# Will this change to a Trainium2 kernel pass its check?

The kernel runs 3 model parts in a row (gpt2xl, stablelm, starcoder3) on the 8 cores of one Trainium2 chip. It is written with Tile and Bass and kept as a source tree under src/, which a build step joins into one file. The check builds it, runs it in the instruction-level simulator with the race detector on, and compares the outputs with a reference. The source before the change passes.

## The change

~~~diff
--- a/src/common/exchange.py
+++ b/src/common/exchange.py
@@ -26,7 +26,7 @@
                               dma_engine_mask=peer.peer_dma_mask)
             else:
                 cc.wait_entry_barrier(synchronizes=[out])
-                cc.wait_inc(sem, sum(p.peer_dma_mask.bit_count() for p in peers), acquire=[out])
+                cc.wait_inc(sem, sum(p.peer_dma_mask.bit_count() for p in peers), acquire=[out[1:8]])
         m.nc.sync.dma_start(out[0], src)
 def opened(m, outs, sems):
     return m.tc.collective(replica_groups=CHIP, sems=sems, shared_outs=outs)
--- a/src/gpt2xl/exchanges.py
+++ b/src/gpt2xl/exchanges.py
@@ -5,7 +5,7 @@
         hi = lo + 16 * (blocks[1] - blocks[0])
         x.scatter(m.mixown[lo:hi, :, :], m.mix[half][:, blocks[0]:blocks[1], :], "R (S a) i f -> S (i a) R f")
 def gather_h2(m, x):
-    for dst, src in zip(m.h2T, (m.h2own[:, 0, 0:c.CUT], m.h2own[:, 0, c.CUT:], m.h2own[:, 1])):
+    for dst, src in zip(m.h2T, (m.h2own[:, 1, 0:c.CUT], m.h2own[:, 1, c.CUT:], m.h2own[:, 0])):
         x.gather(dst.rearrange("p r k t -> p r (k t)"), src.rearrange("p k t -> p (k t)"), "R p f -> S p R f")
 def scatter_part(m, x, b):
     x.scatter(m.recv[b], m.part[b % 2], "R (S a) n -> S (R a) n")
--- a/src/gpt2xl/plan.py
+++ b/src/gpt2xl/plan.py
@@ -3,9 +3,9 @@
 def place(m):
     p = m.arena.place
     m.hT = [p(f"hT{h}", "D", h * 9984, [128, c.KT, c.HALF]) for h in range(2)]
-    tiles = ((0, c.CUT), (5376, c.KT - c.CUT), (9984, c.KT))
+    tiles = ((9984, c.CUT), (15360, c.KT - c.CUT), (0, c.KT))
     m.h2T = [p(f"h2T{i}", "D", at, [128, 8, n, 48]) for i, (at, n) in enumerate(tiles)]
-    m.recv = [p(f"recv{b}", "D", b * 3200, [128, c.D]) for b in range(c.BLOCKS)]
+    m.recv = [p(f"recv{b}", "D", at, [128, c.D]) for b, at in enumerate((9984, 13184, 0, 3200, 6400, 9600))]
     m.wqk = [p(f"wqk{i}", "E", 3328 * i, [128, c.KT, 128]) for i in range(3)]
     m.wv = p("wv", "E", 9984, [128, c.KT, 192])
     m.w24 = p("w24", "E", 14976, [128, c.KT, 192])
--- a/src/gpt2xl/up.py
+++ b/src/gpt2xl/up.py
@@ -2,7 +2,7 @@
 from src.gpt2xl import config as c
 ACT = mybir.ActivationFunctionType
 def tokens(m, half, k):
-    if half:
+    if not half:
         return m.h2T[2][:, :, k, :]
     return m.h2T[0][:, :, k, :] if k < c.CUT else m.h2T[1][:, :, k - c.CUT, :]
 def leave(m, s, half, f, bank, read):
@@ -13,12 +13,12 @@
     mark = m.act.tick(m.nc.scalar.activation(dst, src, ACT.Gelu_apprx_tanh, bias=m.cols1[:, 56 + f:57 + f]))
     bank.freed = (mark,)
     s.last(m.act, bank.f32, hid, m.cols1)
-def run(m, s, half, banks, after_first=None):
-    for group in ((0, 1, 2, 3), (4, 5, 6)) if not half else [(f,) for f in range(c.FT)]:
+def run(m, s, half, banks, groups, after_first=None):
+    for group in groups:
         marks = {}
         for ks in (range(c.CUT), range(c.CUT, c.KT)):
             for f in group:
-                bank = banks[(c.FT * half + f) % len(banks)]
+                bank = banks[f % len(banks)]
                 w = m.wup[:, :, 128 * f:128 * f + 128] if f < 6 else m.wup6
                 if not ks[0]:
                     m.pe.wait(*bank.freed)
@@ -26,10 +26,10 @@
                     inst = m.nc.tensor.matmul(bank.f32[:, 0:c.HALF], w[:, k, :], tokens(m, half, k), start=k == 0, stop=k == c.KT - 1)
                 marks[f] = m.pe.tick(inst)
                 s.last(m.pe, bank.f32, m.wup if f < 6 else m.wup6)
-            s.last(m.pe, *(m.h2T[2:] if half else m.h2T[0:1 + (ks[0] > 0)]))
+            s.last(m.pe, *(m.h2T[0:1 + (ks[0] > 0)] if half else m.h2T[2:]))
             if after_first and ks[0]:
                 after_first(marks[group[0]])
                 after_first = None
         for f in group:
-            leave(m, s, half, f, banks[(c.FT * half + f) % len(banks)], marks[f])
+            leave(m, s, half, f, banks[f % len(banks)], marks[f])
 
--- a/src/schedule.py
+++ b/src/schedule.py
@@ -59,11 +59,9 @@
     def loads_of_the_next(mark):
         weights(m, s, [(m.wd2, "stablelm_w_down")], mark)
         hidden2.up_weights(m, s)
-        keys3.load(m, s, m.V3, "v_past")
-    with section(m, "up0") as s:
-        up.run(m, s, 0, m.bank[0:4], loads_of_the_next)
+        down2.load_selectors(m, s)
     with section(m, "up1") as s:
-        up.run(m, s, 1, m.bank[0:4])
+        up.run(m, s, 1, m.bank[0:4], ((0, 1, 2, 3), (4, 5, 6)), loads_of_the_next)
 def block(m, x, b, banks, before=None):
     with section(m, f"down{b}") as s:
         if before:
@@ -72,81 +70,90 @@
     exchanges.scatter_part(m, x, b)
 def gpt2xl_down(m, x):
     low, high = m.bank[0:4], m.bank[4:8]
-    block(m, x, 0, high, lambda s: project3.load(m, s))
-    block(m, x, 1, low, lambda s: down2.load_selectors(m, s))
-    block(m, x, 2, high)
-    centred = {}
-    def sums(s):
+    block(m, x, 0, high)
+    block(m, x, 1, low)
+    with section(m, "up0") as s:
+        up.run(m, s, 0, high, [(f,) for f in range(4)])
         mark = finish.run(m, s, (0, 1), low, c2.STATS, enter2.statistics(m, s))
-        centred[0] = enter2.centre(m, s, mark)
-    block(m, x, 3, low, sums)
-    with section(m, "turn2") as s:
-        enter2.turn(m, s, centred[0], m.bank[0])
+        centred = enter2.centre(m, s, mark)
+        up.run(m, s, 0, high, [(f,) for f in range(4, 7)])
+        enter2.turn(m, s, centred, low[0])
     enter2.gather(m, x)
     exchanges.send_y0(m, x)
-    block(m, x, 4, high, lambda s: project3.key_value_weights(m, s))
-    block(m, x, 5, low)
 def ahead(m, x):
+    low, high = m.bank[0:4], m.bank[4:8]
+    block(m, x, 5, high)
+    block(m, x, 2, low, lambda s: project3.load(m, s))
     with section(m, "ahead") as s:
+        ready = ahead2.hidden(m, s, m.bank[4:7])
+        first = ahead2.down(m, s, 0, (m.bank[7], m.bank[0]), ready)
+        second = ahead2.down(m, s, 1, m.bank[1:3], ready)
+        first(s)
+    enter3.gather_parts(m, x, 0)
+    with section(m, "ahead_b") as s:
+        second(s)
+    enter3.gather_parts(m, x, 1)
+    block(m, x, 3, high, lambda s: enter3.selectors(m, s))
+    block(m, x, 4, low)
+    m.todo.add(hidden2.units(m, m.bank[5:8]) + down2.units(m, (m.bank[7], m.bank[5], m.bank[6])))
+def starcoder3_enter(m, x):
+    with section(m, "rows3") as s:
+        mark = enter3.sums(m, s, m.bank[4])
         weights(m, s, [(m.wo3, "starcoder3_w_o")])
+        m.todo.fill(s)
+        mark = enter3.spread(m, s, mark, m.bank[0])
+        m.todo.fill(s)
+        mark = enter3.centre(m, s, mark, m.bank[0])
+        h3 = enter3.turn(m, s, mark, m.bank[1])
         wide = lambda name: m.ins["starcoder3_" + name][None, :].partition_broadcast(24)
         m.stream.load(s, m.b3w, [(m.b3w[:, a:a + n], wide(name)) for a, name, n in ((0, "b_q", 384), (384, "b_k", 32), (416, "b_v", 32))])
-        ready = ahead2.hidden(m, s, m.bank[4:7])
-        ahead2.down(m, s, 0, (m.bank[7], m.bank[0]), ready)
-    enter3.gather_parts(m, x, 0)
-    with section(m, "ahead_b") as s:
-        ahead2.down(m, s, 1, m.bank[1:3], ready)
-    enter3.gather_parts(m, x, 1)
-    m.todo.add(hidden2.units(m, m.bank[5:8]) + down2.units(m, (m.bank[7], m.bank[5], m.bank[6])))
+        project3.run(m, s, h3, m.bank[2])
+def starcoder3_wait(m, x):
+    project3.scatter(m, x)
+    down2.scatter_a(m, x)
     with section(m, "finish_b") as s:
+        m.todo.fill(s, 2)
+        finish.run(m, s, (2, 3, 4, 5), m.bank[0:4], c1.CHUNKS)
         m.todo.fill(s, 3)
-        finish.run(m, s, (2, 3, 4, 5), m.bank[0:4], c1.CHUNKS)
-        enter3.selectors(m, s)
-        m.todo.fill(s, 4)
-def starcoder3_enter(m, x):
-    down2.scatter_a(m, x)
     exchanges.gather_rest(m, x)
-    with section(m, "rows3") as s:
-        mark = enter3.sums(m, s, m.bank[4])
-        enter3.own_columns(m, s, mark)
+    exchanges.store_y0(m)
+    with section(m, "own3") as s:
+        enter3.own_columns(m, s)
         m.stream.load(s, m.bo3w, [(m.bo3w, m.ins["starcoder3_b_o"][None, :].partition_broadcast(24))])
-        m.todo.fill(s)
-        mark = enter3.centre(m, s, enter3.spread(m, s, mark, m.bank[0]), m.bank[0])
-        m.todo.fill(s)
-        project3.run(m, s, enter3.turn(m, s, mark, m.bank[1]), m.bank[2])
-    project3.scatter(m, x)
-    exchanges.store_y0(m)
-    with section(m, "wait3") as s:
-        m.todo.fill(s, 6)
-        m.todo.flush(s)
-    assert not m.todo.units
-    for n in range(2):
-        down2.scatter_b(m, x, n)
+        m.todo.fill(s, 3)
 def starcoder3_attend(m, x):
     past, new = m.bank[1:3], m.bank[3]
     with section(m, "scores3") as s:
+        turned = rotary3.key(m, s)
+        views, marks = scores3.past_scores(m, s, rotary3.query(m, s, m.bank[0]), past)
+        m.todo.fill(s)
+        new_mark = scores3.new_scores(m, s, rotary3.key_columns(m, s, m.bank[4], turned), new)
+        m.todo.flush(s)
         m.act.tick(m.nc.scalar.activation(m.warm, m.minus_half, mybir.ActivationFunctionType.Exp))
         s.last(m.act, m.warm, m.minus_half)
-        turned = rotary3.key(m, s)
-        views, marks = scores3.past_scores(m, s, rotary3.query(m, s, m.bank[0]), past)
-        new_mark = scores3.new_scores(m, s, rotary3.key_columns(m, s, m.bank[4], turned), new)
-        m.sp.wait(new_mark)
+        keys3.load(m, s, m.V3, "v_past", new_mark)
     exchanges.store_rest(m)
     with section(m, "values3") as s:
         mark = scores3.minus_max(m, s, views, marks, new_mark, new, past, m.bank[0])
+        m.todo.fill(s)
         marks = scores3.exponentials(m, s, views, mark, new, past)
-        values3.run(m, s, marks, m.bank[4], m.bank[5])
+        m.todo.fill(s, 3)
+        values3.run(m, s, marks, m.bank[4], m.bank[0])
+        m.todo.flush(s)
     values3.gather(m, x)
-    with section(m, "finish2") as s:
-        down2.finish(m, s, m.bank[0])
+    for n in range(2):
+        down2.scatter_b(m, x, n)
+    with section(m, "warm3") as s:
         warm.keep(m, s, m.bank[7], 8)
-    down2.send(m, x)
 def starcoder3_leave(m, x):
     with section(m, "output3") as s:
         output3.run(m, s, m.bank[6])
     output3.gather(m, x)
+    with section(m, "finish2") as s:
+        down2.finish(m, s, m.bank[0])
+    down2.send(m, x)
+    output3.store(m)
     down2.store(m)
-    output3.store(m)
 def phase(m, sems, outs, *stages):
     with exchange.opened(m, outs, sems) as cc:
         x = exchange.Phase(m, cc)
@@ -163,6 +170,7 @@
     phase(m, 5, [m.mixown, m.K24, m.V24], gpt2xl_attention)
     phase(m, 3, m.h2T, gpt2xl_middle)
     gpt2xl_up(m)
-    phase(m, 13, [*m.recv, m.h1T, m.y0all, m.p16, m.p8], gpt2xl_down, ahead)
-    phase(m, 12, [m.recvA, m.recvB, m.q72, m.kn, m.vn, m.mixall, m.y0rest, m.y1a, m.y1b, m.y2], starcoder3_enter, starcoder3_attend, starcoder3_leave)
+    phase(m, 5, [*m.recv[0:2], m.h1T, m.y0all], gpt2xl_down)
+    phase(m, 8, [*m.recv[2:6], m.p16, m.p8], ahead, starcoder3_enter)
+    phase(m, 12, [m.recvA, m.recvB, m.q72, m.kn, m.vn, m.mixall, m.y0rest, m.y1a, m.y1b, m.y2], starcoder3_wait, starcoder3_attend, starcoder3_leave)
 
--- a/src/stablelm/ahead.py
+++ b/src/stablelm/ahead.py
@@ -34,6 +34,8 @@
     chains = [[(m.hidA[0:c.frows(f), f, :], m.wd2[0:c.frows(f), f, a:a + 512], 0) for f in range(c.FT)] + residual(m, slice(0, 64), a)
               for a in (1024 * n, 1024 * n + 512)]
     outs, mark = gemm.beside(m, s, c.NA, 512, banks, chains, ready[0], later={3: ready[1]})
-    for g, line in enumerate((m.dve, m.act)):
-        flip.copied(m, s, line, m.partA[n][:, 512 * g:512 * g + 512], outs[g], mark, banks[g])
+    def follow(s):
+        for g, line in enumerate((m.dve, m.act)):
+            flip.copied(m, s, line, m.partA[n][:, 512 * g:512 * g + 512], outs[g], mark, banks[g])
+    return follow
 
--- a/src/stablelm/enter.py
+++ b/src/stablelm/enter.py
@@ -24,10 +24,10 @@
     mark = m.pe.tick(inst)
     s.last(m.pe, m.xhatl, m.ident, bank.f32)
     gain, bias = (m.cols2[:, a:a + 16].unsqueeze(2).to_broadcast([128, 16, 16]) for a in (0, 16))
-    m.dve.wait(mark)
     for j in range(2):
         part = ps.rearrange("p (k j a) -> p j k a", k=16, j=2)[:, j]
-        tmp = m.gained[:, j, :].rearrange("p (k a) -> p k a", k=16)
+        tmp = m.gained.rearrange("p (k a) -> p k a", k=16)
+        m.dve.wait(mark)
         mark = m.dve.tick(nc.vector.tensor_tensor(tmp, part, gain, ALU.mult))
         m.dve.wait(mark)
         mark = m.dve.tick(nc.vector.tensor_tensor(m.h1own[j], tmp, bias, ALU.add))
--- a/src/stablelm/plan.py
+++ b/src/stablelm/plan.py
@@ -7,14 +7,14 @@
     m.wgu = p("wgu", "C", 40960, [128, c.KT, 128])
     m.wd2 = p("wd2", "A", 0, [128, c.FT, c.D])
     m.sel = p("sel", "G", 14976, [96, c.NA + c.NB])
-    m.xhatl = p("xhatl", "D", 2048, [96, c.D])
-    m.gained = p("gained", "D", 0, [128, 2, 256], F32)
+    m.xhatl = p("xhatl", "E", 8192, [96, c.D])
+    m.gained = p("gained", "E", 12288, [128, 256], F32)
     m.h1own = [p(f"h1own{j}", "G", 13952 + 512 * j, [128, c.KT, 16]) for j in range(2)]
-    m.h1T = p("h1T", "F", 11136, [128, 16, 256])
-    m.siluA = p("siluA", "F", 3072, [128, c.FT, c.NA], F32)
+    m.h1T = p("h1T", "E", 0, [128, 16, 256])
+    m.siluA = p("siluA", "F", 11136, [128, c.FT, c.NA], F32)
     m.hidA = p("hidA", "B", 41504, [128, c.FT, c.NA])
     m.partA = [p(f"partA{n}", "F", 2048 * n, [64, c.D // 2]) for n in range(2)]
-    m.recvA = p("recvA", "F", 4736, [64, c.D])
+    m.recvA = p("recvA", "F", 12672, [64, c.D])
     m.hid2 = p("hid2", "G", 0, [128, c.FT, c.NB])
     m.silu = [p(f"silu{i}", "G", 1536 + 512 * i, [128, c.NB], F32) for i in range(2)]
     m.part2 = [p(f"part2{n}", "B", 2048 * n, [128, 1024]) for n in range(2)]
--- a/src/starcoder3/enter.py
+++ b/src/starcoder3/enter.py
@@ -7,10 +7,10 @@
     x.gather(m.p16[:, 1024 * n:1024 * n + 1024], m.partA[n][1:33:2, :], "R p n -> S (R p) n")
     x.gather(m.p8[64 * n:64 * n + 64, :], m.partA[n][33:49:2, :], "R p n -> S (R p) n")
 def selectors(m, s):
-    src = m.ident.rearrange("p (g t) -> p g t", g=4).unsqueeze(2).to_broadcast([128, 4, 4, 32])
-    mark = m.dve.tick(m.nc.vector.tensor_copy(m.spread.rearrange("p g (h t) -> p g h t", h=4), src))
-    s.last(m.dve, m.spread, m.ident)
-    return mark
+    for n, to in enumerate(m.spread):
+        src = m.ident[:, 64 * n:64 * n + 64].rearrange("p (g t) -> p g t", g=2).unsqueeze(2).to_broadcast([128, 2, 4, 32])
+        m.dve.tick(m.nc.vector.tensor_copy(to.rearrange("p g (h t) -> p g h t", h=4), src))
+    s.last(m.dve, *m.spread, m.ident)
 def sums(m, s, bank):
     m.pe.wait(*bank.freed)
     for g in range(4):
@@ -37,9 +37,9 @@
     at = 0
     for g, n in enumerate((2, 2, 1, 1)):
         out, src = bank.f32[:, at:at + 6 * n].rearrange("p (i n) -> p i n", n=6), m.st3.unsqueeze(1).to_broadcast([128, n, 6])
-        inst, at = m.nc.tensor.matmul(out, m.spread[:, g, :], src, start=not g, stop=False, skip_group_check=True), at + 6 * n
+        inst, at = m.nc.tensor.matmul(out, m.spread[g // 2][:, g % 2, :], src, start=not g, stop=False, skip_group_check=True), at + 6 * n
     mark = m.pe.tick(inst)
-    s.last(m.pe, m.spread, m.st3, bank.f32)
+    s.last(m.pe, *m.spread, m.st3, bank.f32)
     return mark
 def centre(m, s, mark, bank):
     m.dve.wait(mark)
@@ -48,8 +48,8 @@
     s.last(m.dve, m.mv3, bank.f32)
     root, _ = norm.scales(m, s, m.mv3, c.EPS, mark, bias=False)
     return norm.centred(m, s, m.dve, m.xhat3, m.x3, m.mv3, root)
-def own_columns(m, s, ready):
-    whole = m.stream.load(s, m.x3w, [(m.x3w[:, 512 * g:512 * g + 512], m.x3[c.tokens(g % 4), :]) for g in range(6)], ready, reads=(m.x3,))
+def own_columns(m, s):
+    whole = m.stream.load(s, m.x3w, [(m.x3w[:, 512 * g:512 * g + 512], m.x3[c.tokens(g % 4), :]) for g in range(6)], reads=(m.x3,))
     m.stream.load(s, m.x3own, [(m.x3own, m.x3w[:, bass.ds(m.pid * 384, 384)])], whole, reads=(m.x3w,))
 def turn(m, s, ready, bank):
     nc = m.nc
--- a/src/starcoder3/plan.py
+++ b/src/starcoder3/plan.py
@@ -6,10 +6,10 @@
     m.Kn = p("Kn", "E", 0, [128, c.PAIRS, c.NJ, 128])
     m.V3 = p("V3", "E", 0, [128, c.PAIRS, c.NJ, 128])
     m.w3 = p("w3", "B", 0, [128, c.KT, 448])
-    m.w3s = p("w3s", "F", 0, [128, 2, c.KT, 32])
+    m.w3s = p("w3s", "E", 13312, [128, 2, c.KT, 32])
     m.b3w = p("b3w", "B", 42272, [24, 448])
-    m.p16 = p("p16", "D", 0, [128, c.DIN])
-    m.p8 = p("p8", "D", 4096, [128, c.DIN // 2])
+    m.p16 = p("p16", "D", 12800, [128, c.DIN])
+    m.p8 = p("p8", "D", 16896, [128, c.DIN // 2])
     m.wo3 = p("wo3", "B", 21504, [128, c.KT, 384])
     m.gb3 = p("gb3", "K", 1408, [128, 12, 4])
     m.stage3 = p("stage3", "H", 1024, [12, 512])
@@ -19,41 +19,41 @@
 def enter(m, p):
     m.x3w = m.nc.dram_tensor("x3w", [c.T, c.D], BF16)[:, :]
     m.arena.whole[m.x3w.tensor.name] = m.x3w
+    m.x3 = p("x3", "D", 12800, [128, 512])
+    m.xhat3 = p("xhat3", "D", 13824, [128, 512])
+    m.gained3 = p("gained3", "D", 14848, [128, c.KT, 24], F32)
+    m.h3T = p("h3T", "D", 17152, [128, c.KT, 24])
+    m.spread = [p("spread0", "G", 13952, [128, 2, 128], F32), p("spread1", "D", 18944, [128, 2, 128], F32)]
+    m.st3 = p("st3", "K", 1952, [128, 6], F32)
+    m.mv3 = p("mv3", "K", 2272, [128, 4], F32)
+    m.q3 = p("q3", "B", 0, [24, 448], F32)
+    m.q3low = p("q3low", "B", 1792, [24, 448], F32)
+def attention(m, p):
+    m.q72 = p("q72", "F", 16768, [72, 128], F32)
+    m.kn = p("kn", "F", 17280, [3, 256], F32)
+    m.vn = p("vn", "F", 18304, [3, 256], F32)
+    m.mixall = p("mixall", "B", 39936, [128, 8, 72])
+    m.y2 = p("y2", "E", 0, [24, 8, 384])
+    m.y3low = p("y3low", "H", 3712, [24, 384], F32)
     m.y3 = p("y3", "D", 0, [24, 384])
     m.x3own = p("x3own", "D", 1024, [24, 384])
-    m.gained3 = p("gained3", "D", 4096, [128, c.KT, 24], F32)
-    m.x3 = p("x3", "D", 16640, [128, 512])
-    m.xhat3 = p("xhat3", "D", 17664, [128, 512])
-    m.spread = p("spread", "D", 10496, [128, 4, 128], F32)
-    m.st3 = p("st3", "K", 1952, [128, 6], F32)
-    m.mv3 = p("mv3", "K", 2272, [128, 4], F32)
-    m.h3T = p("h3T", "B", 39936, [128, c.KT, 24])
-    m.q3 = p("q3", "D", 8192, [24, 448], F32)
-    m.q3low = p("q3low", "H", 3712, [24, 448], F32)
-def attention(m, p):
-    m.y2 = p("y2", "E", 0, [24, 8, 384])
-    m.y3low = p("y3low", "H", 3712, [24, 384], F32)
-    m.mixc = p("mixc", "D", 18432, [128, 24, 24])
-    m.q72 = p("q72", "H", 0, [72, 128], F32)
-    m.kn = p("kn", "H", 512, [3, 256], F32)
-    m.vn = p("vn", "H", 1536, [3, 256], F32)
-    m.mixall = p("mixall", "H", 2560, [128, 8, 72])
-    m.vnb = p("vnb", "D", 12544, [3, 256])
-    m.turn = [p(f"turn{i}", "D", 13056 + 512 * i, [72, 128], F32) for i in range(2)]
+    m.turn = [p(f"turn{i}", "D", 6912 + 512 * i, [72, 128], F32) for i in range(2)]
     m.turn += [p(f"turn{i}", "D", i * 1024, [3, 256], F32) for i in (2, 3)]
-    m.qr = p("qr", "D", 14080, [72, 128])
-    m.kr = p("kr", "D", 14336, [3, 256])
-    m.qT3 = p("qT3", "D", 14848, [128, 72])
-    m.kT3 = p("kT3", "D", 15008, [128, 2, 3])
-    m.mx3 = [p(f"mx3{i}", "D", 15040 + 160 * i, [128, 72]) for i in range(3)]
-    m.snb = p("snb", "D", 15520, [3, 72])
-    m.diag = p("diag", "D", 15680, [72, 72])
-    m.neg72 = p("neg72", "D", 15840, [72, 1], F32)
-    m.bo3w = p("bo3w", "D", 15872, [24, 384])
-    m.P3 = p("P3", "D", 6400, [128, c.NJ, c.NS])
-    m.pnew = p("pnew", "D", 8000, [3, 72])
-    m.mixT3 = p("mixT3", "D", 9984, [128, 72])
-    m.rs = p("rs", "D", 10144, [128, 72], F32)
+    m.P3 = p("P3", "D", 4096, [128, c.NJ, c.NS])
+    m.pnew = p("pnew", "D", 5696, [3, 72])
+    m.mixT3 = p("mixT3", "D", 5856, [128, 72])
+    m.rs = p("rs", "D", 6016, [128, 72], F32)
+    m.vnb = p("vnb", "D", 6400, [3, 256])
+    m.qr = p("qr", "D", 7936, [72, 128])
+    m.kr = p("kr", "D", 9984, [3, 256])
+    m.qT3 = p("qT3", "D", 10496, [128, 72])
+    m.kT3 = p("kT3", "D", 10656, [128, 2, 3])
+    m.mx3 = [p(f"mx3{i}", "D", 10688 + 160 * i, [128, 72]) for i in range(3)]
+    m.snb = p("snb", "D", 11168, [3, 72])
+    m.diag = p("diag", "D", 11328, [72, 72])
+    m.neg72 = p("neg72", "D", 11488, [72, 1], F32)
+    m.bo3w = p("bo3w", "D", 11520, [24, 384])
+    m.mixc = p("mixc", "D", 14848, [128, 24, 24])
     m.cosb = p("cosb", "K", 3040, [72, 64])
     m.sinb = p("sinb", "K", 3168, [72, 64])
     m.ss = p("ss", "K", 3296, [72, 2, 64], F32)
--- a/src/starcoder3/project.py
+++ b/src/starcoder3/project.py
@@ -2,11 +2,12 @@
 from src.starcoder3 import config as c
 def load(m, s):
     short = [m.ins["starcoder3_" + n].rearrange("(g p j) n -> p g (j n)", g=6, j=4) for n in ("w_k", "w_v")]
-    m.stream.load(s, m.w3s, [(m.w3s[:, i].rearrange("p (g j) n -> p g (j n)", j=4), w) for i, w in enumerate(short)])
+    ready = m.stream.load(s, m.w3s, [(m.w3s[:, i].rearrange("p (g j) n -> p g (j n)", j=4), w) for i, w in enumerate(short)])
     w_q = m.ins["starcoder3_w_q"].rearrange("(g p j) n -> p g j n", g=6, j=4)
     m.stream.load(s, m.w3, [(m.w3[:, 4 * g:4 * g + 4, 0:384], w_q[:, g]) for g in range(6)])
-def key_value_weights(m, s):
-    m.pool.settle()
+    key_value_weights(m, s, ready)
+def key_value_weights(m, s, ready):
+    m.pool.wait(ready)
     for i in range(2):
         m.pool.tick(m.nc.gpsimd.tensor_copy(m.w3[:, :, 384 + 32 * i:416 + 32 * i], m.w3s[:, i]))
     s.last(m.pool, m.w3, m.w3s)
~~~

## Review

The diff narrows the acquire of the rank-0 branch in src/common/exchange.py to out[1:8] and splits one phase in src/schedule.py into two with semaphore counts 5 and 8. Which ranks write which slice of out, on which semaphore does wait_inc count, and how does a phase open and close?

~~~text
$ cat -n src/common/exchange.py | sed -n '1,60p'
1	from concourse import mybir
2	from concourse.replica_groups import get_cc_xor_peer_info
3	CHIP = [list(range(8))]
4	class Phase:
5	    def __init__(self, m, cc):
6	        self.m, self.cc, self.used = m, cc, 0
7	    def slot(self):
8	        self.used += 1
9	        return self.cc.sems[self.used - 1]
10	    def gather(self, out, src, pattern, **sizes):
11	        sem = self.slot()
12	        inc = self.cc.remote_dma_broadcast_einops(out, src, remote_sem=sem, repeat=pattern, sizes=sizes)
13	        self.cc.wait_inc(sem, inc, acquire=[out])
14	    def scatter(self, out, src, pattern, **sizes):
15	        sem = self.slot()
16	        inc = self.cc.remote_dma_broadcast_einops(out, src, remote_sem=sem, rearrange=pattern, sizes=sizes)
17	        self.cc.wait_inc(sem, inc, acquire=[out])
18	    def to_rank0(self, out, src):
19	        cc, sem, m = self.cc, self.slot(), self.m
20	        peers = [get_cc_xor_peer_info(rank, rank) for rank in range(1, 8)]
21	        for arm in m.tc.SwitchCoreId([mybir.EngineType.Pool], n=256):
22	            rank = arm.logical % 8
23	            if rank:
24	                peer = get_cc_xor_peer_info(arm.logical, rank, node_id_4=arm.node_id_4)
25	                cc.remote_dma(out[rank], src, remote_sem=sem, pid=peer.peer_pid, routing_id=peer.peer_routing_id,
26	                              dma_engine_mask=peer.peer_dma_mask)
27	            else:
28	                cc.wait_entry_barrier(synchronizes=[out])
29	                cc.wait_inc(sem, sum(p.peer_dma_mask.bit_count() for p in peers), acquire=[out])
30	        m.nc.sync.dma_start(out[0], src)
31	def opened(m, outs, sems):
32	    return m.tc.collective(replica_groups=CHIP, sems=sems, shared_outs=outs)
~~~

Ranks 1 to 7 write out[rank] remotely and rank 0 waits for the seven peers; out[0] comes from the sync DMA at line 30, and phase entry and exit lie behind m.tc.collective, which these lines do not show. In src/schedule.py, which sections, loads and collectives run in what order up to the down blocks?

~~~text
$ cat -n src/schedule.py | sed -n '1,80p'
1	from concourse import mybir
2	from src.common import consts, exchange, warm
3	from src.common.lines import section
4	from src.common.stream import tiled
5	from src.gpt2xl import attention, down, exchanges, finish, front, head24, loads, norm2, pads, project, up, vectors
6	from src.gpt2xl import config as c1
7	from src.stablelm import ahead as ahead2
8	from src.stablelm import config as c2
9	from src.stablelm import down as down2
10	from src.stablelm import enter as enter2
11	from src.stablelm import hidden as hidden2
12	from src.starcoder3 import constants as constants3
13	from src.starcoder3 import enter as enter3
14	from src.starcoder3 import keys as keys3
15	from src.starcoder3 import output as output3
16	from src.starcoder3 import project as project3
17	from src.starcoder3 import rotary as rotary3
18	from src.starcoder3 import scores as scores3
19	from src.starcoder3 import values as values3
20	def weights(m, s, names, *after):
21	    for dst, name in names:
22	        m.stream.load(s, dst, tiled(dst, m.ins[name]), *after)
23	def prologue(m):
24	    front.start(m)
25	    vectors.first(m)
26	    consts.make(m)
27	    scratch = m.mixT.rearrange("p k t -> p (k t)")
28	    consts.pick(m, scratch[:, 0:128].rearrange("p (r a) -> p r a", r=8))
29	    constants3.pick8(m, scratch[:, 128:192].rearrange("p (r a) -> p r a", r=8))
30	    constants3.make(m)
31	    pads.first(m)
32	def gpt2xl_attention(m, x):
33	    head24.gather(m, x)
34	    state = ({}, {}, {})
35	    attention.run_a(m, state)
36	    exchanges.scatter_mix(m, x, 0)
37	    attention.run_b(m, state)
38	    exchanges.scatter_mix(m, x, 1)
39	    with section(m, "own") as s:
40	        project.residual(m, s)
41	        constants3.signed_sine(m, s)
42	    with section(m, "b_down") as s:
43	        loads.bias_down(m, s)
44	    with section(m, "head24") as s:
45	        head24.attend(m, s, m.bank[0:5])
46	def gpt2xl_middle(m, x):
47	    with section(m, "project") as s:
48	        mixT = project.turned(m, s, m.bank[0:2])
49	        keys3.load(m, s, m.Kn, "k_past", m.pe.mark())
50	        hidden2.gate_weights(m, s)
51	        pads.repeated(m, s)
52	        mark = project.multiply(m, s, mixT, m.bank[2:6])
53	        norm2.run(m, s, mark, m.bank[6:8] + m.bank[0:2])
54	    exchanges.gather_h2(m, x)
55	    with section(m, "keys") as s:
56	        norm2.with_bias(m, s)
57	        keys3.turn(m, s, m.bank[2:6])
58	def gpt2xl_up(m):
59	    def loads_of_the_next(mark):
60	        weights(m, s, [(m.wd2, "stablelm_w_down")], mark)
61	        hidden2.up_weights(m, s)
62	        keys3.load(m, s, m.V3, "v_past")
63	    with section(m, "up0") as s:
64	        up.run(m, s, 0, m.bank[0:4], loads_of_the_next)
65	    with section(m, "up1") as s:
66	        up.run(m, s, 1, m.bank[0:4])
67	def block(m, x, b, banks, before=None):
68	    with section(m, f"down{b}") as s:
69	        if before:
70	            before(s)
71	        down.run(m, s, b, banks)
72	    exchanges.scatter_part(m, x, b)
73	def gpt2xl_down(m, x):
74	    low, high = m.bank[0:4], m.bank[4:8]
75	    block(m, x, 0, high, lambda s: project3.load(m, s))
76	    block(m, x, 1, low, lambda s: down2.load_selectors(m, s))
77	    block(m, x, 2, high)
78	    centred = {}
79	    def sums(s):
80	        mark = finish.run(m, s, (0, 1), low, c2.STATS, enter2.statistics(m, s))
~~~

The lines show gpt2xl_up loading wd2, up-weights and V3 behind up0's mark, and down blocks following; lines past 80 remain for the diff itself to give. The diff's key_value_weights now waits on the value returned by m.stream.load, with src.common.stream imported at line 4 of schedule.py. What does load return, on which queue does it run, and what do after and reads order?

~~~text
$ cat -n src/common/stream.py | sed -n '1,40p'
1	from src.common.lines import Line
2	RING = 8
3	class Stream:
4	    def __init__(self, m):
5	        self.m, self.n = m, 0
6	        self.slots = [Line(m, f"load{i}", None, step=16) for i in range(RING)]
7	        m.lines += self.slots
8	    def load(self, s, dst, parts, *after, reads=(), by=None):
9	        slot, line = self.slots[self.n % RING], by or self.m.sp
10	        self.n += 1
11	        if slot.n:
12	            line.wait(slot.mark())
13	        line.wait(*after)
14	        for to, src in parts:
15	            mark = slot.tick(line.e.dma_start(to, src))
16	        s.last(slot, dst, *reads)
17	        return mark
18	def tiled(dst, src):
19	    n, rest = divmod(src.shape[0], 128)
20	    parts = [(dst[:, 0:n, :], src[0:n * 128, :].rearrange("(k p) n -> p k n", p=128))]
21	    return parts + ([(dst[0:rest, n, :], src[n * 128:, :])] if rest else [])
~~~

load returns the mark of its last part on a ring slot; the issuing line waits for the slot's earlier load and for after, while s.last records the final access of dst and reads. Since these lines call Line.mark, tick, wait and s.last from src.common.lines, how are waits emitted, and what does a section's opening order for its tiles?

~~~text
$ cat -n src/common/lines.py | sed -n '1,80p'
1	from contextlib import contextmanager
2	class Line:
3	    def __init__(self, m, name, engine, step=1):
4	        self.name, self.e, self.sem, self.step = name, engine, m.tc.alloc_semaphore("line_" + name), step
5	        self.n, self.seen, self.part = 0, {}, None
6	    def tick(self, inst):
7	        inst.then_inc(self.sem, self.step)
8	        self.n += self.step
9	        return self, self.n, self.part
10	    def wait(self, *marks):
11	        for mark in marks:
12	            if mark is None or mark[2] != self.part or self.seen.get(mark[0].name, 0) >= mark[1]:
13	                continue
14	            self.seen[mark[0].name] = mark[1]
15	            self.e.wait_ge(mark[0].sem, mark[1])
16	    def mark(self):
17	        return self, self.n, self.part
18	    def settle(self):
19	        self.wait(self.mark())
20	class Section:
21	    def __init__(self, m, serial):
22	        self.m, self.ends, self.serial = m, {}, serial
23	    def last(self, line, *tensors):
24	        for t in tensors:
25	            name = t.tensor.name
26	            self.ends.setdefault(name, [self.m.arena.whole[name], {}])[1][line.name] = (line, line.n)
27	    def fill(self, done):
28	        for t, by in self.ends.values():
29	            for line, n in by.values():
30	                done.setdefault((line.sem, n), []).append(t)
31	        for line in self.m.lines:
32	            if line.n:
33	                done.setdefault((line.sem, line.n), [])
34	@contextmanager
35	def section(m, name):
36	    done, s = {}, Section(m, m.sections)
37	    m.sections += 1
38	    for line in m.lines:
39	        line.n, line.seen, line.part = 0, {}, s.serial
40	    with m.tc.tile_critical(name=name, done=done):
41	        yield s
42	        s.fill(done)
43	def make(m):
44	    nc = m.nc
45	    m.sections = 0
46	    m.pe, m.act, m.dve, m.pool, m.sp = (
47	        Line(m, n, e) for n, e in (("pe", nc.tensor), ("act", nc.scalar), ("dve", nc.vector), ("pool", nc.gpsimd), ("sp", nc.sync)))
48	    m.lines = [m.pe, m.act, m.dve, m.pool, m.sp]
~~~

Line.wait skips a mark of another section (line 12), so cross-section order rests on the done table that s.last feeds (lines 23-33) into tile_critical. The changed ahead2.down returns follow, which for the second call copies banks in section ahead_b with a mark taken in section ahead; it calls gemm.beside. Does gemm.beside record the banks and operands with s.last, and what does it wait for?

~~~text
$ cat -n src/common/gemm.py | sed -n '1,60p'
1	from concourse import mybir
2	def chain(m, s, out, bank, pairs, *ready, later=None):
3	    m.pe.wait(*ready, *bank.freed)
4	    n = len(pairs)
5	    for k, (lhsT, rhs, *at) in enumerate(pairs):
6	        m.pe.wait(*(later or {}).get(k, ()))
7	        to = out[:, at[0]:at[0] + rhs.shape[-1]] if at else out
8	        inst = m.nc.tensor.matmul(to, lhsT, rhs, start=k == 0, stop=k == n - 1)
9	    mark = m.pe.tick(inst)
10	    _listed(m, s, [bank], pairs)
11	    return mark
12	def _listed(m, s, banks, pairs):
13	    seen = set()
14	    for t in (*(bank.f32 for bank in banks), *(t for pair in pairs for t in pair[:2])):
15	        if t.tensor.name not in seen:
16	            seen.add(t.tensor.name)
17	            s.last(m.pe, t)
18	def twins(m, s, rows, cols, bank, pairs, *ready, later=None):
19	    parts = [bank.f32[a:a + rows, 0:cols] for a in (0, 64)]
20	    m.pe.wait(*ready, *bank.freed)
21	    n = len(pairs)
22	    for k, (lhsT, rhs) in enumerate(pairs):
23	        m.pe.wait((later or {}).get(k))
24	        inst = m.nc.tensor.matmul(parts[k % 2], lhsT, rhs, start=k < 2, stop=k >= n - 2, tile_position=(0, 64 * (k % 2)))
25	    mark = m.pe.tick(inst)
26	    _listed(m, s, [bank], pairs)
27	    return parts, mark
28	def beside(m, s, rows, cols, banks, chains, *ready, later=None):
29	    outs = [bank.f32[a:a + rows, 0:cols] for bank, a in zip(banks, (0, 64))]
30	    m.pe.wait(*ready, *banks[0].freed, *banks[1].freed)
31	    for k in range(max(map(len, chains))):
32	        m.pe.wait((later or {}).get(k))
33	        for g in range(2):
34	            for lhsT, rhs, *at in chains[g][k:k + 1]:
35	                a = at[0] if at else 0
36	                inst = m.nc.tensor.matmul(outs[g][:, a:a + rhs.shape[-1]], lhsT, rhs, start=k == 0, stop=k == len(chains[g]) - 1,
37	                                          tile_position=(lhsT.start_partition(), 64 * g))
38	    mark = m.pe.tick(inst)
39	    _listed(m, s, banks, [*chains[0], *chains[1]])
40	    return outs, mark
41	def summed(m, s, out, low, high, tmp, mark, bank):
42	    m.act.wait(mark)
43	    a = m.act.tick(m.nc.scalar.copy(tmp, low))
44	    m.dve.wait(a)
45	    d = m.dve.tick(m.nc.vector.tensor_tensor(out, tmp, high, mybir.AluOpType.add))
46	    bank.freed = (a, d)
47	    s.last(m.act, tmp, bank.f32)
48	    s.last(m.dve, out, tmp, bank.f32)
~~~

beside waits for its ready marks and both banks' freed marks, and _listed records banks and operands for PE, so section ahead_b meets listed banks. The rows3 hunk loads b3w and discards its mark right before project3.run, where it had been loaded in an earlier section. Does project3.run read b3w in the same section, and behind which wait?

~~~text
$ cat -n src/starcoder3/project.py | sed -n '1,40p'
1	from src.common import gemm
2	from src.starcoder3 import config as c
3	def load(m, s):
4	    short = [m.ins["starcoder3_" + n].rearrange("(g p j) n -> p g (j n)", g=6, j=4) for n in ("w_k", "w_v")]
5	    m.stream.load(s, m.w3s, [(m.w3s[:, i].rearrange("p (g j) n -> p g (j n)", j=4), w) for i, w in enumerate(short)])
6	    w_q = m.ins["starcoder3_w_q"].rearrange("(g p j) n -> p g j n", g=6, j=4)
7	    m.stream.load(s, m.w3, [(m.w3[:, 4 * g:4 * g + 4, 0:384], w_q[:, g]) for g in range(6)])
8	def key_value_weights(m, s):
9	    m.pool.settle()
10	    for i in range(2):
11	        m.pool.tick(m.nc.gpsimd.tensor_copy(m.w3[:, :, 384 + 32 * i:416 + 32 * i], m.w3s[:, i]))
12	    s.last(m.pool, m.w3, m.w3s)
13	def run(m, s, ready, bank):
14	    pairs = [(m.ident[0:24, 0:24], m.b3w)] + [(m.h3T[:, k, :], m.w3[:, k, :]) for k in range(c.KT)]
15	    (low, high), mark = gemm.twins(m, s, 24, 448, bank, pairs, ready[0], later={9: ready[1], 17: ready[2]})
16	    gemm.summed(m, s, m.q3, low, high, m.q3low, mark, bank)
17	def scatter(m, x):
18	    x.scatter(m.q72, m.q3[:, 0:384].rearrange("t (h e) -> t h e", h=3), "R (S t) h e -> S (R t h) e")
19	    x.scatter(m.kn, m.q3[:, 384:416], "R (S t) n -> S t (R n)")
20	    x.scatter(m.vn, m.q3[:, 416:448], "R (S t) n -> S t (R n)")
~~~

run puts (ident, b3w) first among the pairs, and twins waits for ready[0] and freed marks before that matmul (lines 14-15); b3w's load mark reaches neither. Open too: h1T at E 0 beneath V3, spread, x3 and w3s placements. In the enter hunk, do turn's returned marks come from a line that waited for a load?

~~~text
$ cat -n src/starcoder3/enter.py | sed -n '1,80p'
1	from concourse import bass, mybir
2	from src.common import norm
3	from src.common.consts import rows_of
4	from src.starcoder3 import config as c
5	ALU = mybir.AluOpType
6	def gather_parts(m, x, n):
7	    x.gather(m.p16[:, 1024 * n:1024 * n + 1024], m.partA[n][1:33:2, :], "R p n -> S (R p) n")
8	    x.gather(m.p8[64 * n:64 * n + 64, :], m.partA[n][33:49:2, :], "R p n -> S (R p) n")
9	def selectors(m, s):
10	    src = m.ident.rearrange("p (g t) -> p g t", g=4).unsqueeze(2).to_broadcast([128, 4, 4, 32])
11	    mark = m.dve.tick(m.nc.vector.tensor_copy(m.spread.rearrange("p g (h t) -> p g h t", h=4), src))
12	    s.last(m.dve, m.spread, m.ident)
13	    return mark
14	def sums(m, s, bank):
15	    m.pe.wait(*bank.freed)
16	    for g in range(4):
17	        m.nc.tensor.matmul(bank.f32[c.quadrant(g), :], rows_of(m, 0, 32), m.p16[:, 512 * g:512 * g + 512], start=True, stop=False,
18	                           tile_position=(0, 32 * g))
19	    for g in range(4):
20	        half, a = slice(g // 2 * 64, g // 2 * 64 + 64), g % 2 * 512
21	        inst = m.nc.tensor.matmul(bank.f32[c.quadrant(g), :], m.pick8[half, 0:32], m.p8[half, a:a + 512], start=False, stop=True,
22	                                  tile_position=(g // 2 * 64, 32 * g))
23	    mark = m.pe.tick(inst)
24	    s.last(m.pe, m.p16, m.p8, m.pick, m.pick8, bank.f32)
25	    m.act.wait(mark)
26	    a = m.act.tick(m.nc.scalar.copy(m.x3[64:128, :], bank.f32[64:128, :]))
27	    m.dve.wait(mark)
28	    d = m.dve.tick(m.nc.vector.tensor_copy(m.x3[0:64, :], bank.f32[0:64, :]))
29	    bank.freed = (a, d)
30	    m.dve.wait(a, d)
31	    mark = m.dve.tick(m.nc.vector.bn_stats(m.st3, m.x3))
32	    s.last(m.act, m.x3, bank.f32)
33	    s.last(m.dve, m.x3, m.st3, bank.f32)
34	    return mark
35	def spread(m, s, mark, bank):
36	    m.pe.wait(mark, *bank.freed)
37	    at = 0
38	    for g, n in enumerate((2, 2, 1, 1)):
39	        out, src = bank.f32[:, at:at + 6 * n].rearrange("p (i n) -> p i n", n=6), m.st3.unsqueeze(1).to_broadcast([128, n, 6])
40	        inst, at = m.nc.tensor.matmul(out, m.spread[:, g, :], src, start=not g, stop=False, skip_group_check=True), at + 6 * n
41	    mark = m.pe.tick(inst)
42	    s.last(m.pe, m.spread, m.st3, bank.f32)
43	    return mark
44	def centre(m, s, mark, bank):
45	    m.dve.wait(mark)
46	    mark = m.dve.tick(m.nc.vector.bn_aggr(m.mv3[:, 0:2], bank.f32[:, 0:36].rearrange("p (i n) -> p i n", n=6)))
47	    bank.freed = (mark,)
48	    s.last(m.dve, m.mv3, bank.f32)
49	    root, _ = norm.scales(m, s, m.mv3, c.EPS, mark, bias=False)
50	    return norm.centred(m, s, m.dve, m.xhat3, m.x3, m.mv3, root)
51	def own_columns(m, s, ready):
52	    whole = m.stream.load(s, m.x3w, [(m.x3w[:, 512 * g:512 * g + 512], m.x3[c.tokens(g % 4), :]) for g in range(6)], ready, reads=(m.x3,))
53	    m.stream.load(s, m.x3own, [(m.x3own, m.x3w[:, bass.ds(m.pid * 384, 384)])], whole, reads=(m.x3w,))
54	def turn(m, s, ready, bank):
55	    nc = m.nc
56	    xhat = m.xhat3.rearrange("t (p j) -> t j p", j=4)
57	    m.pe.wait(ready, *bank.freed)
58	    for j in range(4):
59	        inst = nc.tensor.transpose(bank.bf16[:, 128 * j:128 * j + 128], xhat[:, j, :], m.ident)
60	    m.dve.wait(m.pe.tick(inst))
61	    s.last(m.pe, m.xhat3, m.ident, bank.f32)
62	    ps = bank.bf16[:, 0:512].rearrange("p (j g t) -> p g j t", j=4, g=4)
63	    marks = []
64	    for g in (0, 2, 4):
65	        gain, bias = (m.gb3[:, v + g:v + g + 2, :].unsqueeze(3).to_broadcast([128, 2, 4, c.T]) for v in (0, 6))
66	        wide = lambda t: t[:, 4 * g:4 * g + 8, :].rearrange("p (g j) t -> p g j t", j=4)
67	        mark = m.dve.tick(nc.vector.tensor_tensor(wide(m.gained3), ps[:, g % 4:g % 4 + 2, :, 0:c.T], gain, ALU.mult))
68	        m.dve.wait(mark)
69	        marks.append(m.dve.tick(nc.vector.tensor_tensor(wide(m.h3T), wide(m.gained3), bias, ALU.add)))
70	    bank.freed = (mark,)
71	    s.last(m.dve, bank.f32, m.gained3, m.h3T, m.gb3)
72	    return marks
~~~

turn's marks are DVE marks behind a PE tick, and no line of turn (lines 54-72) waits for a load's mark. The plan hunks put h1T, xhatl and gained at E 0 to 13312 under V3, loaded in scores3 while values3 still fills todo units. Which lines of src read h1T, xhatl, b3w or V3, and where are fill, flush, units and place defined?

~~~text
$ grep -rnE 'm\.h1T|m\.xhatl|b3w|m\.V3|def (fill|flush|units|residual|place|add)\b|m\.w3s|tile_critical|slots' src
src/starcoder3/values.py:17:            nc.tensor.matmul(out[:, cols], m.V3[:, a, j, :], m.P3[:, j, cols], start=j == 0, stop=False)
src/starcoder3/values.py:23:    s.last(m.pe, m.V3, m.vnb, mix.f32)
src/starcoder3/project.py:5:    m.stream.load(s, m.w3s, [(m.w3s[:, i].rearrange("p (g j) n -> p g (j n)", j=4), w) for i, w in enumerate(short)])
src/starcoder3/project.py:11:        m.pool.tick(m.nc.gpsimd.tensor_copy(m.w3[:, :, 384 + 32 * i:416 + 32 * i], m.w3s[:, i]))
src/starcoder3/project.py:12:    s.last(m.pool, m.w3, m.w3s)
src/starcoder3/project.py:14:    pairs = [(m.ident[0:24, 0:24], m.b3w)] + [(m.h3T[:, k, :], m.w3[:, k, :]) for k in range(c.KT)]
src/starcoder3/plan.py:3:def place(m):
src/starcoder3/plan.py:7:    m.V3 = p("V3", "E", 0, [128, c.PAIRS, c.NJ, 128])
src/starcoder3/plan.py:9:    m.w3s = p("w3s", "F", 0, [128, 2, c.KT, 32])
src/starcoder3/plan.py:10:    m.b3w = p("b3w", "B", 42272, [24, 448])
src/schedule.py:62:        keys3.load(m, s, m.V3, "v_past")
src/schedule.py:93:        m.stream.load(s, m.b3w, [(m.b3w[:, a:a + n], wide(name)) for a, name, n in ((0, "b_q", 384), (384, "b_k", 32), (416, "b_v", 32))])
src/schedule.py:166:    phase(m, 13, [*m.recv, m.h1T, m.y0all, m.p16, m.p8], gpt2xl_down, ahead)
src/common/backlog.py:5:    def add(self, units):
src/common/backlog.py:7:    def fill(self, s, n=1):
src/common/backlog.py:12:    def flush(self, s):
src/common/arena.py:28:    def place(self, name, zone, at, shape, dtype=BF16):
src/common/lines.py:27:    def fill(self, done):
src/common/lines.py:40:    with m.tc.tile_critical(name=name, done=done):
src/common/stream.py:6:        self.slots = [Line(m, f"load{i}", None, step=16) for i in range(RING)]
src/common/stream.py:7:        m.lines += self.slots
src/common/stream.py:9:        slot, line = self.slots[self.n % RING], by or self.m.sp
src/common/tables.py:3:def place(m):
src/build.py:181:    def place(name):
src/gpt2xl/config.py:12:def place(b):
src/gpt2xl/project.py:5:def residual(m, s):
src/gpt2xl/plan.py:3:def place(m):
src/stablelm/down.py:19:def residual(m, cols, a):
src/stablelm/down.py:28:def units(m, banks):
src/stablelm/plan.py:3:def place(m):
src/stablelm/plan.py:10:    m.xhatl = p("xhatl", "D", 2048, [96, c.D])
src/stablelm/plan.py:13:    m.h1T = p("h1T", "F", 11136, [128, 16, 256])
src/stablelm/enter.py:14:    st, mv, out, y = m.st2[OWN, :, :], m.mv2[OWN, :], m.xhatl[OWN, :], m.y0[OWN, :]
src/stablelm/enter.py:23:        inst = nc.tensor.transpose(ps[:, 32 * k:32 * k + 32], m.xhatl[OWN, 128 * k:128 * k + 128], m.ident[OWN, OWN])
src/stablelm/enter.py:25:    s.last(m.pe, m.xhatl, m.ident, bank.f32)
src/stablelm/enter.py:39:        x.gather(m.h1T[:, 8 * j:8 * j + 8, :], m.h1own[j].rearrange("p k a -> p (k a)"), "R p f -> S p R f")
src/stablelm/ahead.py:10:            inst = m.nc.tensor.matmul(bank.f32[:, c.NA * f:c.NA * f + c.NA], w[:, k, :], m.h1T[:, 0:4, 16 * k:16 * k + 16],
src/stablelm/ahead.py:29:    s.last(m.pe, m.h1T, m.wg, m.wu, m.wgu, *(b.f32 for b in banks))
src/stablelm/hidden.py:14:def units(m, banks):
src/stablelm/hidden.py:20:    mark = gemm.chain(m, s, ps, bank, [(w[:, k, cols], m.h1T[:, 4:12, 16 * k:16 * k + 16]) for k in range(c.KT)])
~~~

h1T is read in ahead.py line 10 and hidden.py line 20; b3w is loaded at one line and read at project.py 14, besides these only its placement in plan.py line 10 names it, and units are queued by src/common/backlog.py. Open is how many hidden units still remain when scores3 loads V3, which rests on hidden.py units. How many units does hidden2 give, and what orders their h1T reads?

~~~text
$ cat -n src/stablelm/hidden.py | sed -n '1,60p'
1	from functools import partial
2	from concourse import mybir
3	from src.common import gemm
4	from src.common.stream import tiled
5	from src.stablelm import config as c
6	ACT = mybir.ActivationFunctionType
7	ALU = mybir.AluOpType
8	def gate_weights(m, s):
9	    m.stream.load(s, m.wg, tiled(m.wg, m.ins["stablelm_w_gate"][:, 0:640]))
10	def up_weights(m, s):
11	    g, u = m.ins["stablelm_w_gate"], m.ins["stablelm_w_up"]
12	    m.stream.load(s, m.wu, tiled(m.wu, u[:, 0:640]))
13	    m.stream.load(s, m.wgu, tiled(m.wgu[:, :, 0:64], g[:, 640:704]) + tiled(m.wgu[:, :, 64:128], u[:, 640:704]))
14	def units(m, banks):
15	    chains = [(f, up) for f in range(c.FT) for up in (False, True)][:2 * c.FT - 1]
16	    return [partial(chain, m, f, up, banks[n % len(banks)]) for n, (f, up) in enumerate(chains)]
17	def chain(m, f, up, bank, s):
18	    w, cols = (m.wgu, slice(0, 128)) if f == 5 else (m.wu if up else m.wg, slice(128 * f, 128 * f + 128))
19	    ps, tmp, r = bank.f32[:, 0:c.NB], m.silu[f % 2], c.frows(f)
20	    mark = gemm.chain(m, s, ps, bank, [(w[:, k, cols], m.h1T[:, 4:12, 16 * k:16 * k + 16]) for k in range(c.KT)])
21	    def follow(s):
22	        if not up:
23	            m.act.wait(mark, *m.silu_free[f % 2])
24	            m.silu_ready[f % 2] = m.act.tick(m.nc.scalar.activation(tmp[0:r, :], ps[0:r, :], ACT.Silu))
25	            bank.freed = (m.silu_ready[f % 2],)
26	            s.last(m.act, bank.f32, tmp)
27	        if up or f == 5:
28	            m.dve.wait(mark, m.silu_ready[f % 2])
29	            for here, there in ((slice(0, 64), slice(64, 128)), (slice(64, 128), slice(0, 64))):
30	                inst = m.nc.vector.tensor_tensor(m.hid2[0:r, f, there], tmp[0:r, here], ps[128 - r:128, here], ALU.mult)
31	            d = m.dve.tick(inst)
32	            bank.freed, m.silu_free[f % 2] = (d,), (d,)
33	            s.last(m.dve, bank.f32, tmp, m.hid2)
34	    return follow
~~~

The grep before the last listing showed that hidden.py line 14 defines units and that backlog.py lines 5 to 12 define add, fill and flush. Between the diff's fills, what does fill run, does flush empty the queue or only finish started units, and does either wait for loads on PE?

~~~text
$ cat -n src/common/backlog.py | sed -n '1,30p'
1	from collections import deque
2	class Backlog:
3	    def __init__(self):
4	        self.units, self.late = deque(), None
5	    def add(self, units):
6	        self.units += units
7	    def fill(self, s, n=1):
8	        for _ in range(min(n, len(self.units))):
9	            follow = self.units.popleft()(s)
10	            self.flush(s)
11	            self.late = follow
12	    def flush(self, s):
13	        if self.late:
14	            self.late(s)
15	        self.late = None
~~~

flush only finishes the late unit. With one chain for gate and up together at f==5 (lines 15-18), hidden2 gives 2*FT-1 units if FT is 6; fills up to V3's load pop 1+1+2+3+3+1 = 11, enough if FT is 6, the f==5 literal suggesting it. fill and flush themselves add no wait for a load. Does tile_critical, used at lines.py line 40, insert waits between instructions inside one section?

~~~text
$ grep -rnE 'tile_critical|critical section|inside a critical|within a critical' docs
(library or docs, not printed)
~~~

The Tile page 02-tile.md states that a section's body is raw Bass and Tile puts no waits between its instructions, so Tile puts no wait between the b3w load and its read there. Still open is whether the build stops sooner on the moved placements, which rests on place at src/common/arena.py line 28. Which overlaps or zone sizes does place reject?

~~~text
$ cat -n src/common/arena.py | sed -n '1,60p'
1	from concourse import mybir
2	BF16, F32 = mybir.dt.bfloat16, mybir.dt.float32
3	P = 128
4	SLAB = 212_800
5	ZONE = dict(
6	    A=0,
7	    B=41_600,
8	    C=84_800,
9	    D=129_856,
10	    E=149_824,
11	    F=166_720,
12	    G=186_688,
13	    H=202_112,
14	    K=208_512,
15	)
16	class Bank:
17	    def __init__(self, nc, n):
18	        self.f32 = nc.alloc_psum_tensor(f"bank{n}", [P, 512], F32)[:]
19	        self.bf16 = self.f32.bitcast(BF16)
20	        self.freed = ()
21	class Arena:
22	    def __init__(self, nc):
23	        self.nc = nc
24	        self.base = (nc.sbuf_base + 31) // 32 * 32
25	        self.slab = nc.alloc_sbuf_tensor("slab", [P, SLAB], mybir.dt.uint8)
26	        self.bank = [Bank(nc, n) for n in range(8)]
27	        self.whole = {b.f32.tensor.name: b.f32 for b in self.bank}
28	    def place(self, name, zone, at, shape, dtype=BF16):
29	        size = 4 if dtype == F32 else 2
30	        for n in shape[1:]:
31	            size *= n
32	        start = ZONE[zone] + at
33	        assert start % 32 == 0 and start + size <= SLAB, (name, start, size)
34	        t = self.nc.alloc_sbuf_tensor_at(name, list(shape), dtype, offset=self.base + start)[:]
35	        self.whole[t.tensor.name] = t
36	        return t
~~~

arena.py line 33 asserts alignment and the slab's end, not overlap; w3s ends at E 13312 + 3072 = 16384, below the zone's 16896 (166720 - 149824). So this gives no build stop for it. Open after the reading: deadlock through moved collectives, and PSUM bank reuse. Does the check report the unordered b3w read as a data race?

## Verdict

1. The change moves the b3w load from section ahead into rows3, after enter3.turn and directly before project3.run, where the returned mark is not kept. 2. Before, load and reader lay in different sections, so the done entry from s.last (stream.py 16, lines.py 23-33) let Tile order them. 3. Now both lie in one section. The Tile page says that Tile puts no waits between the instructions of one section body. project.py 14-15 puts (ident, b3w) first; gemm.py 18-24 waits for ready[0], bank.freed and later marks. Those ready marks are DVE marks from enter.py 57-72; no mark of the b3w load reaches PE. backlog.py 7-15 adds no load wait, and the fills precede the load. This should fire: DMA write against PE read of b3w. 4. w3s: key_value_weights now waits for the mark of both parts on one slot (stream.py 14-17); closed. 5. V3 over h1T: the fills up to new_mark pop 11 units; hidden2 gives 2*FT-1, likely 11 with FT 6, and new_mark is a later PE mark; likely closed. 6. The deferred partA copies lose their mark in ahead_b, but beside lists the banks (gemm.py 39), so Tile likely orders the sections. 7. Collective order, the narrowed acquire of out[1:8], and bank sharing stay open, weighed lighter. 8. If the DMA is late, an unwritten b3w could be read instead, but the missing order itself is a race.

Forecast: data race.

## The check

~~~text
tile_stack_gpt2xl_stablelm_starcoder3.py: 46 modules, 1811 lines
E   concourse.bass_interp.WorkerRaceCondition: Worker process crashed during simulation: 1 (exit code 1), 2 (exit code 1), 3 (exit code 1), 4 (exit code 1), 5 (exit code 1), 6 (exit code 1), 7 (exit code 1), 8 (exit code 1)
E   Worker 1 raised bass_rust.RaceCondition: Single-core race (core 0)
E   READ(timed_kernel/b3w_221) without proper synchronization with prior op WRITE(timed_kernel/b3w_221) that updates line_load7 to 96, but this READ only waited on line_load7 >= 80. The prior op is SDMA packets on HWDGE queue of SP (qSPDynamicHW) engines 0,1,2,3,4,5,6,7,8,9,10,11 (#82 on engine 0).
E   Prior Instruction I-3094 :  SP DMACopy wait:S[line_load7]>=80 out=[dt.bfloat16@timed_kernel/b3w_221_set:[[448, 24], [1, 384]]] in=[dt.bfloat16@starcoder3_b_q_set:[[0, 24], [1, 384]]] queue=qSPDynamicHW mode=Copy oob_is_err=True cce_op=AluOpType.bypass single_packet=False ant_dge_precooked=True  update:S[line_load7]+=16 layer=timed_kernel
E   Current Instruction I-3098 :  PE Matmult wait:S[line_dve]>=174 out=[dt.float32@bank2_set:[[512, 24], [1, 448]]] in=[dt.bfloat16@timed_kernel/b3w_221_set:[[448, 24], [1, 448]], dt.bfloat16@timed_kernel/ident_94_set:[[128, 24], [1, 24]]] start_tensor_calc=True stop_tensor_calc=False tile_size=(32, 32) tile_position=(0, 0)  layer=timed_kernel
E   Prior WRITE AP: PhysicalAccessPattern(ap=[[448, 24], [1, 384]], offset=0, dtype=dt.bfloat16, dynamic_ap_info=None, memref='timed_kernel/b3w_221', memsetref='timed_kernel/b3w_221_set', shape_register=None, bass_ap=None)
E   Current READ AP: PhysicalAccessPattern(ap=[[448, 24], [1, 448]], offset=0, dtype=dt.bfloat16, dynamic_ap_info=None, memref='timed_kernel/b3w_221', memsetref='timed_kernel/b3w_221_set', shape_register=None, bass_ap=None)
E   Shadow view of prior WRITE:1788
E   Shadow view of current READ:1895
E   Prior Instruction Traceback:
E     File "test_sim_stack_gpt2xl_stablelm_starcoder3.py", line 1161, in test_tile_stack_gpt2xl_stablelm_starcoder3
E       _rtest()
E     File "test_sim_stack_gpt2xl_stablelm_starcoder3.py", line 867, in test_tile_stack_gpt2xl_stablelm_starcoder3
E       _ret = tile_stack_gpt2xl_stablelm_starcoder3_kernel(tc, ins, outs)
E     File "src/main.py:30, in tile_stack_gpt2xl_stablelm_starcoder3_kernel
E       schedule__run(m)
E     File "src/schedule.py:174, in schedule__run
E       schedule__phase(m, 8, [*m.recv[2:6], m.p16, m.p8], schedule__ahead, schedule__starcoder3_enter)
E     File "src/schedule.py:161, in schedule__phase
E       stage(m, x)
E     File "src/schedule.py:109, in schedule__starcoder3_enter
E       m.stream.load(s, m.b3w, [(m.b3w[:, a:a + n], wide(name)) for a, name, n in ((0, "b_q", 384), (384, "b_k", 32), (416, "b_v", 32))])
E     File "src/common/stream.py:15, in load
E       mark = slot.tick(line.e.dma_start(to, src))
E   Current Instruction Traceback:
E     File "test_sim_stack_gpt2xl_stablelm_starcoder3.py", line 1161, in test_tile_stack_gpt2xl_stablelm_starcoder3
E       _rtest()
E     File "test_sim_stack_gpt2xl_stablelm_starcoder3.py", line 867, in test_tile_stack_gpt2xl_stablelm_starcoder3
E       _ret = tile_stack_gpt2xl_stablelm_starcoder3_kernel(tc, ins, outs)
E     File "src/main.py:30, in tile_stack_gpt2xl_stablelm_starcoder3_kernel
E       schedule__run(m)
E     File "src/schedule.py:174, in schedule__run
E       schedule__phase(m, 8, [*m.recv[2:6], m.p16, m.p8], schedule__ahead, schedule__starcoder3_enter)
E     File "src/schedule.py:161, in schedule__phase
E       stage(m, x)
E     File "src/schedule.py:110, in schedule__starcoder3_enter
E       starcoder3_project__run(m, s, h3, m.bank[2])
E     File "src/starcoder3/project.py:16, in starcoder3_project__run
E       (low, high), mark = common_gemm__twins(m, s, 24, 448, bank, pairs, ready[0], later={9: ready[1], 17: ready[2]})
E     File "src/common/gemm.py:24, in common_gemm__twins
E       inst = m.nc.tensor.matmul(parts[k % 2], lhsT, rhs, start=k < 2, stop=k >= n - 2, tile_position=(0, 64 * (k % 2)))
E   caused by RuntimeError: in instruction I-3098: OpDebugInfo(OpDebugInfoData { op_name: None, tensorizer_id: None, filename: Some("tile_stack_gpt2xl_stablelm_starcoder3.py"), lineno: Some(431), bass_funcname: Some("common_gemm__twins"), kernel_name: Some("test_tile_stack_gpt2xl_stablelm_starcoder3:timed_kernel"), 
E   (The other workers' errors are in this exception's `raised`, and on stderr.)
1 failed
~~~

## Finding the cause

Yes: the check reports a single-core RaceCondition on b3w, the write I-3094 updating load7 to 96 while matmul I-3098 waits for line_dve 174 and was ordered after load7 80 at most. How do the changed lines around schedule.py 97-111, named in the traceback, stand, and where can PE be given the load's mark?

~~~text
$ cat -n src/schedule.py | sed -n '70,130p'
70	    exchanges.scatter_part(m, x, b)
71	def gpt2xl_down(m, x):
72	    low, high = m.bank[0:4], m.bank[4:8]
73	    block(m, x, 0, high)
74	    block(m, x, 1, low)
75	    with section(m, "up0") as s:
76	        up.run(m, s, 0, high, [(f,) for f in range(4)])
77	        mark = finish.run(m, s, (0, 1), low, c2.STATS, enter2.statistics(m, s))
78	        centred = enter2.centre(m, s, mark)
79	        up.run(m, s, 0, high, [(f,) for f in range(4, 7)])
80	        enter2.turn(m, s, centred, low[0])
81	    enter2.gather(m, x)
82	    exchanges.send_y0(m, x)
83	def ahead(m, x):
84	    low, high = m.bank[0:4], m.bank[4:8]
85	    block(m, x, 5, high)
86	    block(m, x, 2, low, lambda s: project3.load(m, s))
87	    with section(m, "ahead") as s:
88	        ready = ahead2.hidden(m, s, m.bank[4:7])
89	        first = ahead2.down(m, s, 0, (m.bank[7], m.bank[0]), ready)
90	        second = ahead2.down(m, s, 1, m.bank[1:3], ready)
91	        first(s)
92	    enter3.gather_parts(m, x, 0)
93	    with section(m, "ahead_b") as s:
94	        second(s)
95	    enter3.gather_parts(m, x, 1)
96	    block(m, x, 3, high, lambda s: enter3.selectors(m, s))
97	    block(m, x, 4, low)
98	    m.todo.add(hidden2.units(m, m.bank[5:8]) + down2.units(m, (m.bank[7], m.bank[5], m.bank[6])))
99	def starcoder3_enter(m, x):
100	    with section(m, "rows3") as s:
101	        mark = enter3.sums(m, s, m.bank[4])
102	        weights(m, s, [(m.wo3, "starcoder3_w_o")])
103	        m.todo.fill(s)
104	        mark = enter3.spread(m, s, mark, m.bank[0])
105	        m.todo.fill(s)
106	        mark = enter3.centre(m, s, mark, m.bank[0])
107	        h3 = enter3.turn(m, s, mark, m.bank[1])
108	        wide = lambda name: m.ins["starcoder3_" + name][None, :].partition_broadcast(24)
109	        m.stream.load(s, m.b3w, [(m.b3w[:, a:a + n], wide(name)) for a, name, n in ((0, "b_q", 384), (384, "b_k", 32), (416, "b_v", 32))])
110	        project3.run(m, s, h3, m.bank[2])
111	def starcoder3_wait(m, x):
112	    project3.scatter(m, x)
113	    down2.scatter_a(m, x)
114	    with section(m, "finish_b") as s:
115	        m.todo.fill(s, 2)
116	        finish.run(m, s, (2, 3, 4, 5), m.bank[0:4], c1.CHUNKS)
117	        m.todo.fill(s, 3)
118	    exchanges.gather_rest(m, x)
119	    exchanges.store_y0(m)
120	    with section(m, "own3") as s:
121	        enter3.own_columns(m, s)
122	        m.stream.load(s, m.bo3w, [(m.bo3w, m.ins["starcoder3_b_o"][None, :].partition_broadcast(24))])
123	        m.todo.fill(s, 3)
124	def starcoder3_attend(m, x):
125	    past, new = m.bank[1:3], m.bank[3]
126	    with section(m, "scores3") as s:
127	        turned = rotary3.key(m, s)
128	        views, marks = scores3.past_scores(m, s, rotary3.query(m, s, m.bank[0]), past)
129	        m.todo.fill(s)
130	        new_mark = scores3.new_scores(m, s, rotary3.key_columns(m, s, m.bank[4], turned), new)
~~~

These lines show that b3w is loaded at schedule.py 109 and read from line 110 on, with the load's value discarded and no PE wait for that load between. The patch keeps the load in rows3, where the change put it, and hands its mark to PE. Does the check pass once the first matmul of project3.run waits for all three parts?

The message names a DMA write of b3w (I-3094, SP, raising line_load7 to 96) and a PE matmul read (I-3098, waiting for line_dve 174) ordered after line_load7 80 at most. The change moved the load from section ahead into rows3, schedule.py line 109, directly before project3.run at line 110, where its mark is not kept. Between the instructions of one section body Tile puts no waits. project.py reads b3w in its first pair, and twins (gemm.py lines 20-24) waits for ready[0], a DVE mark, and bank.freed. In the source before the change, load and read lay in different sections, and the done table that s.last feeds let Tile order them. Now no wait joins the load's three parts to PE.

~~~diff
--- a/src/schedule.py
+++ b/src/schedule.py
@@ -106,7 +106,8 @@
         mark = enter3.centre(m, s, mark, m.bank[0])
         h3 = enter3.turn(m, s, mark, m.bank[1])
         wide = lambda name: m.ins["starcoder3_" + name][None, :].partition_broadcast(24)
-        m.stream.load(s, m.b3w, [(m.b3w[:, a:a + n], wide(name)) for a, name, n in ((0, "b_q", 384), (384, "b_k", 32), (416, "b_v", 32))])
+        biases = m.stream.load(s, m.b3w, [(m.b3w[:, a:a + n], wide(name)) for a, name, n in ((0, "b_q", 384), (384, "b_k", 32), (416, "b_v", 32))])
+        m.pe.wait(biases)
         project3.run(m, s, h3, m.bank[2])
 def starcoder3_wait(m, x):
     project3.scatter(m, x)
~~~

The race on b3w should go away, because PE waits for the last of three increments on the load's slot before the first matmul of project3.run. The check likely passes; another hazard of the change, hidden until now behind this stop, remains possible.

~~~text
tile_stack_gpt2xl_stablelm_starcoder3.py: 46 modules, 1812 lines
Relative error of output 0 in the simulator: 3.959e-03
Relative error of output 1 in the simulator: 5.808e-03
Relative error of output 2 in the simulator: 6.412e-03
1 passed
~~~

## Why

The change moved the b3w load from section ahead into section rows3 in src/schedule.py, directly before project3.run, where the mark that m.stream.load returns is not kept. The page 02-tile.md states that inside a tc.tile_critical() section Tile puts no waits between the instructions. The first pair in src/starcoder3/project.py reads b3w, and twins in src/common/gemm.py waits before that matmul for ready[0], a DVE mark, and bank.freed. The check raised RaceCondition: an SP DMA write raises line_load7 to 96, while the PE read was covered only to 80. The patch kept the mark and added m.pe.wait(biases); the check then passed. In these runs the b3w read held with the load in an earlier section, or in the same section behind a PE wait for its mark, and failed in the same section without that wait.

Read before the verdict: src/common/exchange.py:1-60, src/schedule.py:1-80, src/common/stream.py:1-40, src/common/lines.py:1-80, src/common/gemm.py:1-60, src/starcoder3/project.py:1-40, src/starcoder3/enter.py:1-80, src/stablelm/hidden.py:1-60, src/common/backlog.py:1-30, src/common/arena.py:1-60.
